# Will this change to a Trainium2 kernel pass its check?

The kernel runs 3 model parts in a row (whispd, granmoe, helium) on the 8 cores of one Trainium2 chip. It is written with Tile and Bass and kept as a source tree under src/, which a build step joins into one file. The check builds it, runs it in the instruction-level simulator with the race detector on, and compares the outputs with a reference. The source before the change passes.

## The change

~~~diff
--- a/src/schedule.py
+++ b/src/schedule.py
@@ -39,63 +39,67 @@
 def self_attention(k, index):
     t = k.t
     wait(k, k.pe, ("consts.pool", 1), ("consts.dve", 2))
+    warm.spin(k, 30, bank=3)
     norms.statistics(k, index)
     norms.normalize(k)
+    cross_kv.turned(k, 0, index)
+    cross_kv.lifted(k, 0)
     norms.first_gains(k)
     qkv.seed(k)
     biases.keys(k)
     norms.turn_in(k)
+    cross_kv.product_keys(k, 0, index)
+    cross_kv.keys_copied(k, 0)
+    cross_kv.product_values(k, 0, index)
+    cross_kv.values_copied(k, 0)
     qkv.queries(k, index)
     qkv.keys(k, index)
-    cross_kv.turned(k, 0, index)
-    cross_kv.lifted(k, 0)
+    qkv.values(k, index)
     self_attn.scores(k)
     self_attn.maxima(k)
     consts.below_keys(k, 0, 3)
-    qkv.values(k, index)
     self_attn.rows(k)
     biases.values(k)
     self_attn.shift(k)
-    cross_kv.product_keys(k, 0, index)
-    self_attn.mix(k)
-    cross_kv.keys_copied(k, 0)
     cross_kv.turned(k, 1, index)
     cross_kv.lifted(k, 1)
-    cross_kv.product_values(k, 0, index)
-    cross_kv.values_copied(k, 0)
+    self_attn.mix(k)
+    warm.spin(k, 8, bank=2)
     self_attn.turned(k)
     out_proj.gather(k, "heads", t.mix_t, t.mix_all, ("self.dve", 7))
     source_tiles(k, index)
     out_proj.project(k, "heads", index, "wo", 2, t.mix_all)
 def source_tiles(k, index):
-    for i in range(1, 5):
+    for i in range(1, 4):
         cross_kv.turned(k, i + 1, index)
         cross_kv.lifted(k, i + 1)
         cross_kv.product_keys(k, i, index)
         cross_kv.keys_copied(k, i)
         cross_kv.product_values(k, i, index)
         cross_kv.values_copied(k, i)
+        if i == 1:
+            consts.below_keys(k, 3, 7)
         if i == 2:
-            consts.below_keys(k, 3, 7)
             out_proj.seed_x(k, index)
-        if i == 3:
-            cross_kv.piece(k, 0)
-            consts.below_keys(k, 7, 12)
+    cross_kv.turned(k, 5, index)
+    cross_kv.lifted(k, 5)
+    cross_kv.piece(k, 0)
+    consts.below_keys(k, 7, 12)
     norms.other_gains(k)
 def cross_attention(k, index):
     t = k.t
+    cross_kv.product_keys(k, 4, index)
+    cross_kv.product_values(k, 4, index)
+    cross_q.seed(k)
+    norms.before_cross(k)
+    cross_kv.keys_copied(k, 4)
+    cross_kv.values_copied(k, 4)
     cross_kv.product_keys(k, 5, index)
+    cross_q.emit(k, index)
     cross_kv.product_values(k, 5, index)
-    cross_q.seed(k)
-    wait(k, k.pe, ("kv.vals", 5))
-    warm.spin(k, 6, bank=3)
-    norms.before_cross(k)
     cross_kv.keys_copied(k, 5)
     cross_kv.values_copied(k, 5)
     cross_kv.piece(k, 1)
-    cross_q.emit(k, index)
-    wait(k, k.pe, ("kv.keys", 10))
-    warm.spin(k, 8, bank=6)
     cross_attn.emit(k, lambda: out_proj.seed_bias(k))
     cross_attn.finish(k)
     out_proj.gather(k, "heads2", t.mix_t2, t.mix_all2, ("cross.mix_t", 1))
--- a/src/whispd/cross_kv.py
+++ b/src/whispd/cross_kv.py
@@ -9,7 +9,7 @@
 OWN = 6
 PIECES = ((0, 4), (4, 6))
 KEYS = (6, 5)
-VALUES = (3, 2, 3, 2, 3, 7)
+VALUES = (3, 2, 3, 2, 7, 7)
 def values(t, i):
     return t.values_c[:, i, 0 : HEADS * WIDE].rearrange("p (h e) -> p h e", h=HEADS)
 def turned(k, i, index):
@@ -34,7 +34,7 @@
     t, mem_t = k.t, k.t.mem_t[:, i % 2]
     if i == 0:
         need(k, k.pe, index, "wcv.0")
-    wait(k, k.pe, ("kv.vals", max(i - 1, 0)))
+    wait(k, k.pe, ("kv.vals", 5 if i == 5 else max(i - 1, 0)), ("kv.mem_t", 6 if i == 4 else i + 1))
     chain(k.pe, k.ps[VALUES[i]][:, 0:192], [(mem_t[:, c, :], t.wcv[:, c, :]) for c in range(6)], opens=True).then_inc(k.sem("kv.pv"), 1)
 def keys_copied(k, i):
     wait(k, k.dve, ("kv.pk", i + 1), ("bias.dve", 2))
--- a/src/whispd/loads.py
+++ b/src/whispd/loads.py
@@ -27,12 +27,12 @@
     mem = [Load(f"mem.{a}", k.t.mem[:, a:b, :], mem[:, a:b, :]) for a, b in ((0, 1), (1, 3), (3, 6))]
     return [
         Load("x", k.t.x[:], k.ins["whispd_x"].rearrange("(p r) d -> r p d", p=2)),
+        mem[0],
+        *_rows(k, "wck", "w_ck"),
+        *_rows(k, "wcv", "w_cv"),
         *_rows(k, "wq", "w_q"),
         *_rows(k, "wk", "w_k"),
         *_rows(k, "wv", "w_v"),
-        mem[0],
-        *_rows(k, "wck", "w_ck"),
-        *_rows(k, "wcv", "w_cv"),
         *mem[1:],
         *_rows(k, "wo", "w_o", 2),
         *_rows(k, "wcq", "w_cq"),
--- a/src/whispd/norms.py
+++ b/src/whispd/norms.py
@@ -28,6 +28,7 @@
     k.dve.wait_ge(k.sem("gains.dve"), 2)
     k.act.wait_ge(k.sem("gains.dve"), 2)
 def before_cross(k):
+    wait(k, k.pe, ("kv.vals", 4))
     prenorm.residual(k, "ln_c", residual(k, "heads"), _of(k, c.GAIN_C), _of(k, c.BIAS_C), 2, k.t.h_t[:, :, 0:96])
 def before_mlp(k):
     prenorm.residual(k, "ln_m", residual(k, "heads2"), _of(k, c.GAIN_M), _of(k, c.BIAS_M), 2, k.t.h_t[:, :, 0:96])
--- a/src/whispd/qkv.py
+++ b/src/whispd/qkv.py
@@ -35,6 +35,7 @@
 def values(k, index):
     t, pe, bank = k.t, k.pe, k.ps[3]
     need(k, pe, index, "wv.0")
+    wait(k, pe, ("kv.vals", 1))
     for j in range(2):
         last = chain(pe, bank[0:ROWS, j * 192 : j * 192 + 192], [(t.h_t[:, c, j * 96 : j * 96 + 96], t.wv[:, c, :]) for c in range(6)], opens=j == 0)
     last.then_inc(k.sem("qkv.pe"), 1)
~~~

## Review

The diff reorders src/schedule.py and moves PSUM banks in src/whispd/cross_kv.py. What do the turned, lifted, product and copied functions wait for and increment, and which banks do they use?

~~~text
$ cat -n src/whispd/cross_kv.py | sed -n '1,75p'
1	from src.common import exchange
2	from src.common.matmul import chain
3	from src.common.order import wait
4	from src.common.stream import need
5	from src.common.transpose import turn
6	from src.whispd import biases
7	from src.whispd.config import E, HEADS, WIDE
8	from src.whispd.qkv import pair_and_third
9	OWN = 6
10	PIECES = ((0, 4), (4, 6))
11	KEYS = (6, 5)
12	VALUES = (3, 2, 3, 2, 3, 7)
13	def values(t, i):
14	    return t.values_c[:, i, 0 : HEADS * WIDE].rearrange("p (h e) -> p h e", h=HEADS)
15	def turned(k, i, index):
16	    t = k.t
17	    need(k, k.pe, index, f"mem.{(0, 1, 1, 3, 3, 3)[i]}")
18	    wait(k, k.pe, ("kv.mem_t", i))
19	    turn(k.pe, [(k.pb[7][:, c * 128 : c * 128 + 128], t.mem[:, i, c:768:6]) for c in range(6)], t.ident).then_inc(k.sem("kv.turned"), 1)
20	def lifted(k, i):
21	    t = k.t
22	    wait(k, k.act, ("kv.turned", i + 1), ("kv.pv", max(i - 1, 0)))
23	    k.act.copy(out=t.mem_t[:, i % 2], in_=k.pb[7][:, 0:768].rearrange("p (c r) -> p c r", c=6)).then_inc(k.sem("kv.mem_t"), 1)
24	def product_keys(k, i, index):
25	    t, ps, mem_t = k.t, k.ps[KEYS[i % 2]], k.t.mem_t[:, i % 2]
26	    if i == 0:
27	        need(k, k.pe, index, "wck.0")
28	        wait(k, k.pe, ("bias.dve", 2))
29	    wait(k, k.pe, ("kv.keys", max(2 * i - 2, 0)), ("kv.mem_t", i + 1))
30	    for n, (out, cols) in enumerate(pair_and_third(ps, 128)):
31	        last = chain(k.pe, out, [(t.wck[:, c, cols], mem_t[:, c, :]) for c in range(6)], opens=n == 0)
32	    last.then_inc(k.sem("kv.pk"), 1)
33	def product_values(k, i, index):
34	    t, mem_t = k.t, k.t.mem_t[:, i % 2]
35	    if i == 0:
36	        need(k, k.pe, index, "wcv.0")
37	    wait(k, k.pe, ("kv.vals", max(i - 1, 0)))
38	    chain(k.pe, k.ps[VALUES[i]][:, 0:192], [(mem_t[:, c, :], t.wcv[:, c, :]) for c in range(6)], opens=True).then_inc(k.sem("kv.pv"), 1)
39	def keys_copied(k, i):
40	    wait(k, k.dve, ("kv.pk", i + 1), ("bias.dve", 2))
41	    biases.keys_out(k, k.t.keys_c[0:E, i], k.ps[KEYS[i % 2]], 0, 128, k.sem("kv.keys"))
42	def values_copied(k, i):
43	    wait(k, k.act, ("kv.pv", i + 1))
44	    by_head = k.ps[VALUES[i]][:, 0:192].rearrange("r (h e) -> r h e", h=HEADS)
45	    k.act.copy(out=values(k.t, i)[:, :, 0:E], in_=by_head).then_inc(k.sem("kv.vals"), 1)
46	def piece(k, n):
47	    t, (lo, hi) = k.t, PIECES[n]
48	    wait(k, k.pool, ("kv.keys", 2 * hi), ("kv.vals", hi))
49	    flat = lambda ap: ap.rearrange("p i h e -> p (i h e)")
50	    exchange.across_halves(k, f"kv.in{n}", [
51	        (flat(t.keys_c[0:E, OWN + lo : OWN + hi]), flat(t.keys_c[0:E, lo:hi])),
52	        tuple(t.values_c[:, a + lo : a + hi].rearrange("p i w -> p (i w)") for a in (OWN, 0)),
53	    ])
~~~

The functions of src/whispd/cross_kv.py use bank 7 for turned, banks 6 and 5 for keys, and banks 3, 2, 3, 2, 3, 7 for values; product_keys(0) waits for bias.dve 2. From the diff header, what is the old order in src/schedule.py, and which phases come before and after the moved calls?

~~~text
$ cat -n src/schedule.py | sed -n '1,80p'
1	from src.common import consts, exchange, stream, tables, vectors, warm
2	from src.common.order import wait
3	from src.granmoe import combine, experts, fold
4	from src.granmoe import loads as granmoe_loads
5	from src.granmoe import tokens as granmoe_tokens
6	from src.helium import attend, cache, output
7	from src.helium import loads as helium_loads
8	from src.helium import qkv as helium_qkv
9	from src.helium import tokens as helium_tokens
10	from src.whispd import biases, cross_attn, cross_kv, cross_q, handover, loads, mlp, norms, out_proj, qkv, self_attn
11	NORM = 18
12	def emit(k):
13	    early, late = granmoe_loads.weights(k)
14	    every = loads.weights(k) + early + helium_loads.caches(k) + late + helium_loads.weights(k)
15	    index = {load.name: i for i, load in enumerate(every)}
16	    enter(k, every)
17	    whispd(k, index)
18	    granmoe(k, index)
19	    helium(k, index)
20	    settle(k)
21	def enter(k, every):
22	    stream.issue(k, every, 0, 1)
23	    vectors.fetch(k, k.sp, "gain", loads.group(k, "gain"))
24	    stream.issue(k, every, 1)
25	    tables.logs(k)
26	    k.locate()
27	    vectors.fetch(k, k.pool, "keys", loads.group(k, "keys"))
28	    consts.emit(k)
29	    vectors.fetch(k, k.pool, "values", loads.group(k, "values"))
30	    exchange.meet(k)
31	    for name in ("cross", "mlp"):
32	        vectors.fetch(k, k.pool, name, loads.group(k, name))
33	    vectors.fetch(k, k.pool, "granmoe", granmoe_loads.vectors(k))
34	    vectors.fetch(k, k.pool, "helium", helium_loads.vectors(k))
35	def whispd(k, index):
36	    self_attention(k, index)
37	    cross_attention(k, index)
38	    feed_forward(k, index)
39	def self_attention(k, index):
40	    t = k.t
41	    wait(k, k.pe, ("consts.pool", 1), ("consts.dve", 2))
42	    norms.statistics(k, index)
43	    norms.normalize(k)
44	    norms.first_gains(k)
45	    qkv.seed(k)
46	    biases.keys(k)
47	    norms.turn_in(k)
48	    qkv.queries(k, index)
49	    qkv.keys(k, index)
50	    cross_kv.turned(k, 0, index)
51	    cross_kv.lifted(k, 0)
52	    self_attn.scores(k)
53	    self_attn.maxima(k)
54	    consts.below_keys(k, 0, 3)
55	    qkv.values(k, index)
56	    self_attn.rows(k)
57	    biases.values(k)
58	    self_attn.shift(k)
59	    cross_kv.product_keys(k, 0, index)
60	    self_attn.mix(k)
61	    cross_kv.keys_copied(k, 0)
62	    cross_kv.turned(k, 1, index)
63	    cross_kv.lifted(k, 1)
64	    cross_kv.product_values(k, 0, index)
65	    cross_kv.values_copied(k, 0)
66	    self_attn.turned(k)
67	    out_proj.gather(k, "heads", t.mix_t, t.mix_all, ("self.dve", 7))
68	    source_tiles(k, index)
69	    out_proj.project(k, "heads", index, "wo", 2, t.mix_all)
70	def source_tiles(k, index):
71	    for i in range(1, 5):
72	        cross_kv.turned(k, i + 1, index)
73	        cross_kv.lifted(k, i + 1)
74	        cross_kv.product_keys(k, i, index)
75	        cross_kv.keys_copied(k, i)
76	        cross_kv.product_values(k, i, index)
77	        cross_kv.values_copied(k, i)
78	        if i == 2:
79	            consts.below_keys(k, 3, 7)
80	            out_proj.seed_x(k, index)
~~~

The old source calls biases.keys at line 46, biases.values at line 57 and product_keys(0) at line 59, whereas the diff puts product_keys(0) and keys_copied(0) ahead of biases.values. Both wait for bias.dve 2. From the import of biases there: does biases.keys alone bring bias.dve to 2, and on which engine and bank?

~~~text
$ cat -n src/whispd/biases.py | sed -n '1,70p'
1	from src.common.kinds import ADD
2	from src.common.matmul import row
3	from src.common.order import wait
4	from src.whispd.config import B_CK, B_CV, B_K, B_V, E
5	def keys(k):
6	    t, dve, bank = k.t, k.dve, k.ps[6]
7	    for n, first in enumerate((B_CK, B_K)):
8	        for h in range(3):
9	            at, column = E if h == 1 else 0, 3 * n + h
10	            last = row(k.pe, bank[at : at + E, column : column + 1], t.rows[0:1, first + h * E : first + h * E + E], t.ones[0:1, 0:1], opens=column < 2)
11	    last.then_inc(k.sem("bias.pe"), 1)
12	    wait(k, dve, ("bias.pe", 1))
13	    by_head = bank[:, 0:6].rearrange("e (n h) -> e n h", n=2)
14	    for some, heads in ((slice(0, E), slice(0, 3, 2)), (slice(E, 2 * E), slice(1, 2))):
15	        dve.tensor_copy(out=t.k_bias[some, :, heads], in_=by_head[some, :, heads]).then_inc(k.sem("bias.dve"), 1)
16	def values(k):
17	    t, bank = k.t, k.ps[1]
18	    wait(k, k.pe, ("vec.values", 48))
19	    for n, first in enumerate((B_CV, B_V)):
20	        last = row(k.pe, bank[:, 192 * n : 192 * n + 192], t.ones[0:1, 0:128], t.rows[0:1, first : first + 192], opens=n == 0)
21	    last.then_inc(k.sem("bias.pe"), 1)
22	    wait(k, k.dve, ("bias.pe", 2))
23	    k.dve.tensor_copy(out=t.v_bias[:].rearrange("p n v -> p (n v)"), in_=bank[:, 0:384]).then_inc(k.sem("bias.dve"), 1)
24	def keys_out(k, out, bank, n, width, sem):
25	    t, dve = k.t, k.dve
26	    both = bank[0:E, 0 : 2 * width].rearrange("e (h r) -> e h r", h=2)
27	    wide = t.k_bias[0:E, n, 0:3:2].rearrange("e (h o) -> e h o", o=1).broadcast_to([E, 2, width])
28	    dve.tensor_tensor(out=out[:, 0:3:2, :], in0=both, in1=wide, op=ADD).then_inc(sem, 1)
29	    dve.tensor_scalar(out=out[:, 1, :], in0=bank[E : 2 * E, 0:width], scalar1=t.k_bias[E : 2 * E, n, 1:2], scalar2=None, op0=ADD).then_inc(sem, 1)
~~~

The diff hunk of src/whispd/norms.py and the calls norms.turn_in and first_gains of src/schedule.py lead here: which banks and waits do the norm phases use?

~~~text
$ cat -n src/whispd/norms.py | sed -n '1,45p'
1	from src.common import prenorm
2	from src.common.order import wait
3	from src.common.stream import need
4	from src.whispd import config as c
5	from src.whispd.out_proj import residual
6	def _of(k, first):
7	    return k.t.gains[:, first : first + 6]
8	def _tiles(k):
9	    return [[(k.t.x[:, i, lo : lo + 384], lo, []) for lo in (0, 384)] for i in range(2)]
10	def statistics(k, index):
11	    need(k, k.dve, index, "x")
12	    prenorm.statistics(k, "ln_a", _tiles(k))
13	def normalize(k):
14	    prenorm.normalize(k, "ln_a", _tiles(k))
15	def first_gains(k):
16	    t = k.t
17	    k.dve.wait_ge(k.sem("vec.gain"), 32)
18	    k.dve.tensor_copy(out=t.gains[:, 0:12], in_=t.gains_in[:, 0:12]).then_inc(k.sem("gains.dve"), 1)
19	def turn_in(k):
20	    t = k.t
21	    k.dve.wait_ge(k.sem("gains.dve"), 1)
22	    k.act.wait_ge(k.sem("gains.dve"), 1)
23	    ready = [[("ln_a.dve", 8 + 2 * i), ("consts.pool", 1)] for i in range(2)]
24	    prenorm.transposed(k, "ln_a", 2, _of(k, c.GAIN_A), _of(k, c.BIAS_A), 2, t.h_t, ready)
25	def other_gains(k):
26	    wait(k, k.dve, ("vec.cross", 48), ("vec.mlp", 80))
27	    k.dve.tensor_copy(out=k.t.gains[:, 12:36], in_=k.t.gains_in[:, 12:36]).then_inc(k.sem("gains.dve"), 1)
28	    k.dve.wait_ge(k.sem("gains.dve"), 2)
29	    k.act.wait_ge(k.sem("gains.dve"), 2)
30	def before_cross(k):
31	    prenorm.residual(k, "ln_c", residual(k, "heads"), _of(k, c.GAIN_C), _of(k, c.BIAS_C), 2, k.t.h_t[:, :, 0:96])
32	def before_mlp(k):
33	    prenorm.residual(k, "ln_m", residual(k, "heads2"), _of(k, c.GAIN_M), _of(k, c.BIAS_M), 2, k.t.h_t[:, :, 0:96])
~~~

In src/whispd/biases.py lines 14-15 two copies in biases.keys bring bias.dve to 2 before biases.values, so that early wait has its increments ahead of it. In src/whispd/norms.py turn_in and before_cross lead to prenorm. Which banks, engines and semaphore waits does prenorm use for the transposes?

~~~text
$ cat -n src/common/prenorm.py | sed -n '1,80p'
1	from src.common.kinds import ADD, FN, MUL, SUB
2	from src.common.order import wait
3	from src.common.transpose import turn
4	EPS = 1e-5
5	def statistics(k, name, tiles):
6	    t, d = k.t, k.sem(name + ".dve")
7	    for i, tile in enumerate(tiles):
8	        for j, (src, _, waits) in enumerate(tile):
9	            wait(k, k.dve, *waits)
10	            k.dve.bn_stats(out=t.ln_stats[:, i, j, :], in_=src).then_inc(d, 1)
11	        k.dve.wait_ge(d, 3 * i + 2)
12	        k.dve.bn_aggr(out=t.ln_mean[:, i, :], in_=t.ln_stats[:, i].rearrange("p a b -> p (a b)")).then_inc(d, 1)
13	        rstd(k, name, i)
14	def rstd(k, name, i):
15	    t, a = k.t, k.sem(name + ".act")
16	    wait(k, k.act, (name + ".dve", 3 * i + 3))
17	    k.act.activation(out=t.ln_rstd[:, i : i + 1], in_=t.ln_mean[:, i, 1:2], func=FN.Ln, bias=EPS).then_inc(a, 1)
18	    k.act.wait_ge(a, 2 * i + 1)
19	    k.act.activation(out=t.ln_rstd[:, i : i + 1], in_=t.ln_rstd[:, i : i + 1], func=FN.Exp, scale=-0.5).then_inc(a, 1)
20	def normalize(k, name, tiles):
21	    t, d = k.t, k.sem(name + ".dve")
22	    for i, tile in enumerate(tiles):
23	        k.dve.wait_ge(k.sem(name + ".act"), 2 * i + 2)
24	        for src, first, _ in tile:
25	            xn = t.xn[:, i, first : first + src.shape[-1]]
26	            k.dve.tensor_scalar(out=xn, in0=src, scalar1=t.ln_mean[:, i, 0:1], scalar2=t.ln_rstd[:, i : i + 1], op0=SUB, op1=MUL).then_inc(d, 1)
27	def normalize_banks(k, name, tile):
28	    t, d = k.t, k.sem(name + ".dve")
29	    (one, _, _), (two, first, _) = tile
30	    k.dve.wait_ge(k.sem(name + ".act"), 2)
31	    k.dve.scalar_tensor_tensor(out=t.ln_shift[:], in0=t.ln_mean[:, 0, 0:1], scalar=-1.0, in1=t.ln_rstd[:, 0:1], op0=MUL, op1=MUL).then_inc(d, 1)
32	    k.dve.tensor_scalar(out=t.xn[:, 0, 0:first], in0=one, scalar1=t.ln_mean[:, 0, 0:1], scalar2=t.ln_rstd[:, 0:1], op0=SUB, op1=MUL).then_inc(d, 1)
33	    wait(k, k.act, (name + ".dve", 4))
34	    k.act.activation(out=t.xn[:, 0, first:768], in_=two, func=FN.Identity, scale=t.ln_rstd[:, 0:1], bias=t.ln_shift[:, 0:1]).then_inc(k.sem(name + ".act"), 1)
35	def transposed(k, name, m, gain, bias, bank, out, ready_at):
36	    t, rows = k.t, 96 * m
37	    for i in range(m):
38	        wait(k, k.pe, *ready_at[i])
39	        for part in (0, 1):
40	            dst = k.pb[bank + part]
41	            last = turn(k.pe, [(dst[:, c * rows + i * 96 : c * rows + i * 96 + 96], t.xn[:, i, 3 * part + c : 768 : 6]) for c in range(3)], t.ident)
42	            if i == m - 1:
43	                last.then_inc(k.sem(name + ".pe"), 1)
44	    k.dve.wait_ge(k.sem(name + ".pe"), 1)
45	    for c in range(3):
46	        src = k.pb[bank][:, c * rows : (c + 1) * rows]
47	        k.dve.tensor_scalar(out=out[:, c, :], in0=src, scalar1=gain[:, c : c + 1], scalar2=bias[:, c : c + 1], op0=MUL, op1=ADD).then_inc(k.sem(name + ".lo"), 1)
48	    k.act.wait_ge(k.sem(name + ".pe"), 2)
49	    for c in range(3, 6):
50	        src = k.pb[bank + 1][:, (c - 3) * rows : (c - 2) * rows]
51	        k.act.activation(out=out[:, c, :], in_=src, func=FN.Identity, scale=gain[:, c : c + 1], bias=bias[:, c : c + 1]).then_inc(k.sem(name + ".hi"), 1)
52	def residual(k, name, tile, gain, bias, bank, out):
53	    statistics(k, name, [tile])
54	    normalize_banks(k, name, tile)
55	    transposed(k, name, 1, gain, bias, bank, out, [[(name + ".dve", 5), (name + ".act", 3)]])
56	ORDER = (0, 3, 1, 4, 2, 5)
57	def ready(k, engine, name, c):
58	    engine.wait_ge(k.sem(name + (".lo" if c < 3 else ".hi")), c % 3 + 1)
~~~

prenorm.py lines 38-51 put the turn_in transposes into pb banks 2 and 3, and the Activation engine reads bank 3 at line 51, counting ln_a.hi. The diff puts product_values(0), bank 3, behind turn_in, with only product_keys(0) and keys_copied(0) between them. From the qkv hunk: do the later queries, keys and values wait for ln_a.hi, and which banks and waits do they use?

~~~text
$ cat -n src/whispd/qkv.py | sed -n '1,60p'
1	from src.common.kinds import ds
2	from src.common.matmul import chain, row
3	from src.common.order import wait
4	from src.common.prenorm import ORDER, ready
5	from src.common.stream import need
6	from src.whispd import biases
7	from src.whispd.config import B_Q, E, ROWS
8	def pair_and_third(bank, n):
9	    return ((bank[:, 0:n], slice(0, 2 * E)), (bank[0:E, n : 2 * n], slice(2 * E, 3 * E)))
10	def seed(k):
11	    wait(k, k.pe, ("vec.keys", 48))
12	    for i, (out, cols) in enumerate(pair_and_third(k.ps[4], ROWS)):
13	        row(k.pe, out, k.t.rows[0:1, B_Q + cols.start : B_Q + cols.stop], k.t.ones[0:1, 0:ROWS], opens=i == 0)
14	def queries(k, index):
15	    t, act, bank = k.t, k.sem("qkv.act"), k.ps[4]
16	    need(k, k.pe, index, "wq.0")
17	    mine = ds(k.at.pe_rows, ROWS)
18	    for out, cols in pair_and_third(bank, ROWS):
19	        for c in ORDER:
20	            if cols.start == 0:
21	                ready(k, k.pe, "ln_a", c)
22	            last = chain(k.pe, out, [(t.wq[:, c, cols], t.h_t[:, c, mine])])
23	    last.then_inc(k.sem("qkv.pe"), 1)
24	    k.act.wait_ge(k.sem("qkv.pe"), 1)
25	    k.act.copy(out=t.queries[0:E, 0:3:2, :], in_=bank[0:E, 0 : 2 * ROWS].rearrange("e (h q) -> e h q", h=2)).then_inc(act, 1)
26	    k.act.copy(out=t.queries[0:E, 1, :], in_=bank[E : 2 * E, 0:ROWS]).then_inc(act, 1)
27	def keys(k, index):
28	    t, pe = k.t, k.pe
29	    need(k, pe, index, "wk.0")
30	    for i, (out, cols) in enumerate(pair_and_third(k.ps[2], 2 * ROWS)):
31	        last = chain(pe, out, [(t.wk[:, c, cols], t.h_t[:, c, :]) for c in range(6)], opens=i == 0)
32	    last.then_inc(k.sem("qkv.pe"), 1)
33	    wait(k, k.dve, ("qkv.pe", 2), ("bias.dve", 2))
34	    biases.keys_out(k, t.keys[0:E], k.ps[2], 1, 2 * ROWS, k.sem("qkv.dve"))
35	def values(k, index):
36	    t, pe, bank = k.t, k.pe, k.ps[3]
37	    need(k, pe, index, "wv.0")
38	    for j in range(2):
39	        last = chain(pe, bank[0:ROWS, j * 192 : j * 192 + 192], [(t.h_t[:, c, j * 96 : j * 96 + 96], t.wv[:, c, :]) for c in range(6)], opens=j == 0)
40	    last.then_inc(k.sem("qkv.pe"), 1)
41	    k.act.wait_ge(k.sem("qkv.pe"), 3)
42	    k.act.copy(out=t.values[:, :, :, 0:E], in_=bank[0:ROWS, 0:384].rearrange("r (j h e) -> r j h e", j=2, h=3)).then_inc(k.sem("qkv.act"), 1)
~~~

The bank 3 overlap of the turn_in read and product_values(0) is open. From the names pb, ps, wait and spin in the diff and the printed files: where are the pb and ps views made, and where are wait, need, turn and spin defined?

~~~text
$ grep -rnE '(\.pb\b *=|\.ps\b *=|"pb"|"ps"|def (wait|need|spin|turn|chain|row|issue|ready)\(|psum|PSUM|ln_a|"kv\.(pv|vals|mem_t|keys)")' src
src/main.py:16:    with slab, banks as psum:
src/main.py:17:        k = Context(tc, ins, psum, shared.PLACES + whispd_plan.PLACES + granmoe_plan.PLACES + helium_plan.PLACES)
src/schedule.py:90:    wait(k, k.pe, ("kv.vals", 5))
src/schedule.py:97:    wait(k, k.pe, ("kv.keys", 10))
src/common/transpose.py:1:def turn(pe, blocks, ident):
src/common/warm.py:1:def spin(k, count, bank=7):
src/common/arena.py:26:def banks(psum):
src/common/arena.py:27:    wide = psum[:, :].bitcast(BF16)
src/common/arena.py:28:    f32 = [psum[:, 512 * b : 512 * (b + 1)] for b in range(8)]
src/common/arena.py:34:        nc.psum_tensor("banks", [128, 8 * 512], F32),
src/common/stream.py:9:def issue(k, loads, first=0, end=None):
src/common/stream.py:19:def need(k, engine, index, name):
src/common/order.py:1:def wait(k, engine, *conditions):
src/common/matmul.py:1:def chain(pe, out, pairs, opens=False):
src/common/matmul.py:6:def row(pe, out, ones, bias, opens=False):
src/common/context.py:4:    def __init__(self, tc, ins, psum, placings):
src/common/context.py:9:        self.ps, self.pb = arena.banks(psum)
src/common/prenorm.py:57:def ready(k, engine, name, c):
src/whispd/cross_attn.py:17:        wait(k, k.pe, *(((("cq.act", 2), ("kv.keys", 8), ("consts.below", 12)), (("kv.keys", 12),), ())[j]))
src/whispd/cross_attn.py:40:    wait(k, k.pe, ("cross.exp", u - 1) if u >= 2 else ("kv.vals", 6))
src/whispd/cross_kv.py:18:    wait(k, k.pe, ("kv.mem_t", i))
src/whispd/cross_kv.py:22:    wait(k, k.act, ("kv.turned", i + 1), ("kv.pv", max(i - 1, 0)))
src/whispd/cross_kv.py:23:    k.act.copy(out=t.mem_t[:, i % 2], in_=k.pb[7][:, 0:768].rearrange("p (c r) -> p c r", c=6)).then_inc(k.sem("kv.mem_t"), 1)
src/whispd/cross_kv.py:29:    wait(k, k.pe, ("kv.keys", max(2 * i - 2, 0)), ("kv.mem_t", i + 1))
src/whispd/cross_kv.py:37:    wait(k, k.pe, ("kv.vals", max(i - 1, 0)))
src/whispd/cross_kv.py:38:    chain(k.pe, k.ps[VALUES[i]][:, 0:192], [(mem_t[:, c, :], t.wcv[:, c, :]) for c in range(6)], opens=True).then_inc(k.sem("kv.pv"), 1)
src/whispd/cross_kv.py:41:    biases.keys_out(k, k.t.keys_c[0:E, i], k.ps[KEYS[i % 2]], 0, 128, k.sem("kv.keys"))
src/whispd/cross_kv.py:43:    wait(k, k.act, ("kv.pv", i + 1))
src/whispd/cross_kv.py:45:    k.act.copy(out=values(k.t, i)[:, :, 0:E], in_=by_head).then_inc(k.sem("kv.vals"), 1)
src/whispd/cross_kv.py:48:    wait(k, k.pool, ("kv.keys", 2 * hi), ("kv.vals", hi))
src/whispd/qkv.py:21:                ready(k, k.pe, "ln_a", c)
src/whispd/norms.py:12:    prenorm.statistics(k, "ln_a", _tiles(k))
src/whispd/norms.py:14:    prenorm.normalize(k, "ln_a", _tiles(k))
src/whispd/norms.py:23:    ready = [[("ln_a.dve", 8 + 2 * i), ("consts.pool", 1)] for i in range(2)]
src/whispd/norms.py:24:    prenorm.transposed(k, "ln_a", 2, _of(k, c.GAIN_A), _of(k, c.BIAS_A), 2, t.h_t, ready)
src/granmoe/tokens.py:8:def ready(k, engine, slot):
src/helium/loads.py:2:READ_OUT = (("kv.pv", 6),)
~~~

In qkv.py line 21 PE waits for ln_a.hi through ready in queries, which the diff places after product_values(0); cross_kv.py printed no such wait. The grep pointed to src/common/order.py, arena.py and stream.py. Does wait add anything hidden or drop any pair, which could order the bank 3 accesses?

~~~text
$ cat -n src/common/order.py | sed -n '1,30p'
1	def wait(k, engine, *conditions):
2	    for name, count in conditions:
3	        engine.wait_ge(k.sem(name), count)
~~~

From the same grep, src/common/stream.py defines issue and need. Does need on wcv.0 depend on an Activation count?

~~~text
$ cat -n src/common/stream.py | sed -n '1,35p'
1	RING, TRICKLE = 8, 3
2	class Load:
3	    def __init__(self, name, dst, src, after=(), trickle=False):
4	        self.name, self.dst, self.src, self.after, self.trickle = name, dst, src, after, trickle
5	def slot(k, i):
6	    return k.sem(f"stream.{i % RING}")
7	def complete(k, engine, i):
8	    engine.wait_ge(slot(k, i), 16 * (i // RING + 1))
9	def issue(k, loads, first=0, end=None):
10	    for i, load in list(enumerate(loads))[first:end]:
11	        for name, count in load.after:
12	            k.sp.wait_ge(k.sem(name), count)
13	        ahead = i - (TRICKLE if load.trickle else RING)
14	        if ahead >= 0:
15	            complete(k, k.sp, ahead)
16	        if load.trickle and i >= RING:
17	            complete(k, k.sp, i - RING)
18	        k.sp.dma_start(out=load.dst, in_=load.src).then_inc(slot(k, i), 16)
19	def need(k, engine, index, name):
20	    complete(k, engine, index[name])
~~~

The diff moves turned(1) and lifted(1) ahead of self_attn.mix and adds a spin in bank 2 before self_attn.turned. Which banks do scores, maxima, rows, shift, mix and turned use, and what do they wait for?

~~~text
$ cat -n src/whispd/self_attn.py | sed -n '1,80p'
1	from src.common import softmax
2	from src.common.kinds import ds
3	from src.common.matmul import chain
4	from src.common.order import wait
5	from src.common.transpose import turn
6	from src.whispd.config import E, HEADS, ROWS, SCALE, WIDE
7	SHIFTED = (4, 2)
8	def scores(k):
9	    t, ps, pe = k.t, k.ps, k.pe
10	    ident = t.ident[0:ROWS, 0:ROWS]
11	    wait(k, pe, ("consts.pool", 3), ("consts.dve", 3), ("qkv.act", 2), ("qkv.dve", 2))
12	    for bank, heads in ((4, (0, 1)), (2, (2,))):
13	        n = len(heads)
14	        wide = t.mask[:, ds(k.at.pe_mask, 192)].rearrange("q (o r) -> q o r", o=1).broadcast_to([ROWS, n, 192])
15	        chain(pe, ps[bank][0:ROWS, 0 : n * 192].rearrange("q (h r) -> q h r", h=n), [(ident, wide)], opens=True)
16	        for i, h in enumerate(heads):
17	            last = chain(pe, ps[bank][0:ROWS, i * 192 : i * 192 + 192], [(t.queries[:, h, :], t.keys[:, h, :])])
18	        last.then_inc(k.sem("self.pe"), 1)
19	def maxima(k):
20	    t, ps = k.t, k.ps
21	    done, dve = k.sem("self.pe"), k.sem("self.dve")
22	    k.dve.wait_ge(done, 1)
23	    softmax.negated_max(k.dve, t.neg[:, 0:2], ps[4][0:ROWS, 0:384].rearrange("q (h r) -> q h r", h=2)).then_inc(dve, 1)
24	    k.dve.wait_ge(done, 2)
25	    softmax.negated_max(k.dve, t.neg[:, 2:3], ps[2][0:ROWS, 0:192]).then_inc(dve, 1)
26	def rows(k):
27	    t, ps, pe = k.t, k.ps, k.pe
28	    done = k.sem("self.pe")
29	    wait(k, pe, ("self.dve", 2))
30	    for h in range(HEADS):
31	        last = softmax.max_row(pe, ps[5][E : E + 1, h * 96 : h * 96 + 96], t.neg[:, h : h + 1], t.ident)
32	    last.then_inc(done, 1)
33	    k.act.wait_ge(done, 3)
34	    k.act.copy(out=t.queries[E : E + 1], in_=ps[5][E : E + 1, 0:288].rearrange("e (h q) -> e h q", h=3)).then_inc(k.sem("self.act"), 1)
35	def shift(k):
36	    t, ps, pe = k.t, k.ps, k.pe
37	    done = k.sem("self.pe")
38	    strip = t.mask_t[:].rearrange("r j q -> r (j q)")
39	    for j, bank in enumerate(SHIFTED):
40	        hidden = strip[:, ds(k.at.pe_mask + 96 * j, 96)].rearrange("r (o q) -> r o q", o=1).broadcast_to([ROWS, HEADS, 96])
41	        chain(pe, ps[bank][0:ROWS, 0:288].rearrange("r (h q) -> r h q", h=3), [(t.ident[0:ROWS, 0:ROWS], hidden)], opens=True)
42	    wait(k, pe, ("self.act", 1))
43	    for j, bank in enumerate(SHIFTED):
44	        for h in range(HEADS):
45	            last = chain(pe, ps[bank][0:ROWS, h * 96 : h * 96 + 96], [(t.keys[:, h, j * 96 : j * 96 + 96], t.queries[:, h, :])])
46	        last.then_inc(done, 1)
47	        k.act.wait_ge(done, 4 + j)
48	        softmax.weights(k.act, t.probs[:, j, :], ps[bank][0:ROWS, 0:288], SCALE).then_inc(k.sem("self.act"), 1)
49	def mix(k):
50	    t, ps, pe = k.t, k.ps, k.pe
51	    done = k.sem("self.pe")
52	    wait(k, pe, ("qkv.act", 3))
53	    for j in range(2):
54	        wait(k, pe, ("self.act", 2 + j))
55	        for h in range(HEADS):
56	            last = chain(pe, ps[5][0:ROWS, h * WIDE : h * WIDE + WIDE], [(t.probs[:, j, h * 96 : h * 96 + 96], t.values[:, j, h, :])], opens=j == 0 and h == 0)
57	    last.then_inc(done, 1)
58	    wait(k, k.dve, ("self.pe", 6), ("bias.dve", 3))
59	    mixed = ps[5][0:ROWS, 0 : HEADS * WIDE].rearrange("q (h e) -> q h e", h=HEADS)
60	    softmax.divide(k.dve, t.mixed[:].rearrange("q (h e) -> q h e", h=HEADS), mixed, t.inverse[:], k.sem("self.dve"), 2, t.v_bias[0:ROWS, 1, :])
61	def turned(k):
62	    t, done = k.t, k.sem("self.pe")
63	    wait(k, k.pe, ("self.dve", 6))
64	    turn(k.pe, [(k.pb[4][0:32, j * 96 : j * 96 + 96], t.mixed[:, j:192:6]) for j in range(6)], t.ident).then_inc(done, 1)
65	    k.dve.wait_ge(done, 7)
66	    k.dve.tensor_copy(out=t.mix_t[:], in_=k.pb[4][0:32, 0:576]).then_inc(k.sem("self.dve"), 1)
~~~

In order.py wait only emits wait_ge per pair; in stream.py need waits for DMA counts, so neither printed helper waits for ln_a.hi. The grep pointed to src/common/arena.py lines 26-34. Do pb[3] and ps[3] name the same bytes of one PSUM bank?

~~~text
$ cat -n src/common/arena.py | sed -n '1,45p'
1	import math
2	from types import SimpleNamespace
3	from concourse import mybir
4	from src.common.kinds import BF16, F32, width
5	FIRST, END = 16512, 229344
6	REGIONS = {}
7	_at = 0
8	for _name, _size in (("stream", 59904), ("experts", 98304), ("consts", 12800), ("state", 41824)):
9	    REGIONS[_name] = (_at, _size)
10	    _at += _size
11	assert FIRST + _at <= END, FIRST + _at
12	def lay(region, start, rows):
13	    out, at = [], start
14	    for name, shape, dtype in rows:
15	        size = math.prod(shape[1:]) * width(dtype)
16	        out.append((name, shape, dtype, region, at))
17	        at += -(-size // 32) * 32
18	    assert at <= REGIONS[region][1], (region, start, at)
19	    return out, at
20	def place(nc, placings):
21	    t = SimpleNamespace()
22	    for name, shape, dtype, region, at in placings:
23	        tensor = nc.alloc_sbuf_tensor_at(name, list(shape), dtype, offset=FIRST + REGIONS[region][0] + at)
24	        setattr(t, name, tensor)
25	    return t
26	def banks(psum):
27	    wide = psum[:, :].bitcast(BF16)
28	    f32 = [psum[:, 512 * b : 512 * (b + 1)] for b in range(8)]
29	    b16 = [wide[:, 1024 * b : 1024 * (b + 1)] for b in range(8)]
30	    return f32, b16
31	def slab(nc):
32	    return (
33	        nc.sbuf_tensor("slab", [128, END - FIRST], mybir.dt.uint8),
34	        nc.psum_tensor("banks", [128, 8 * 512], F32),
35	    )
~~~

The same grep pointed to src/common/matmul.py, whose chain is called in product_values. Does chain itself emit any wait before the first write of bank 3?

~~~text
$ cat -n src/common/matmul.py | sed -n '1,20p'
1	def chain(pe, out, pairs, opens=False):
2	    last = None
3	    for i, (lhs_t, rhs) in enumerate(pairs):
4	        last = pe.matmul(out, lhsT=lhs_t, rhs=rhs, start=opens and i == 0, stop=i == len(pairs) - 1, skip_group_check=True)
5	    return last
6	def row(pe, out, ones, bias, opens=False):
7	    return chain(pe, out, [(ones, bias)], opens)
8	def split(width, piece=512):
9	    return [(a, min(width, a + piece)) for a in range(0, width, piece)]
~~~

arena.py 26-30 makes pb[3] a BF16 view of the same bank as ps[3], and matmul.py 1-5 emits no wait. The turn_in read at prenorm.py 51 and the product_values(0) write at cross_kv.py 38 therefore meet in bank 3 with no printed wait between them. What does the check report?

## Verdict

1. The change moves product_keys(0) and product_values(0) from behind queries to behind norms.turn_in and ahead of queries.
2. Bank 3: prenorm.py 39-41 transposes part 1 into pb[3]; the Activation engine reads 576 BF16 columns (3 c times 192 rows) at lines 49-51, counting ln_a.hi. cross_kv.py 38 writes ps[3][:, 0:192], 768 bytes of that range. arena.py 26-30 makes both the same bank.
3. Before, queries stood ahead on PE, and qkv.py 21 waited for every ln_a.hi count.
4. Now PE meets need on wcv.0, bias.dve 2, kv.keys 0, kv.vals 0 and kv.mem_t 1. bias.dve is counted by DVE (biases.py 15). kv.mem_t 1 comes from lifted(0), which is emitted ahead of the Activation reads of turn_in. stream.py 7-8 counts DMA. order.py and matmul.py add nothing. The write can overtake the read: this hazard likely fires.
5. Early bias wait: biases.py 14-15 reaches 2 in biases.keys, so it does not block; bank 6 is guarded by it.
6. Later bank 3: the added kv.vals 1 in qkv.values orders it behind values_copied(0).
7. Values 4 in bank 7 waits for kv.mem_t 6, after the lifted(5) read; values 5 waits for kv.vals 5. These are closed.
8. Open: cross_q, out_proj and warm.spin, whose code was not read, and before_cross, which uses pb[2] and pb[3] (norms.py 31, prenorm.py 39-41) and was not traced further. They weigh less than step 4, which likely is reported as a data race.

Forecast: data race.

## The check

~~~text
tile_stack_whispd_granmoe_helium.py: 46 modules, 1621 lines
E   concourse.bass_interp.WorkerRaceCondition: Worker process crashed during simulation: 1 (exit code 1), 2 (exit code 1), 3 (exit code 1), 4 (exit code 1), 5 (exit code 1), 6 (exit code 1), 7 (exit code 1), 8 (exit code 1)
E   Worker 1 raised bass_rust.PsumBankConflict: PSUM bank conflict (core 0): PE WRITE(banks) and the earlier Activation READ(banks) both use PSUM bank 3, partitions 0-31, and nothing orders them: the earlier instruction is Activation instruction #7 and engine PE is only synchronized with Activation instructions through #5. Two engines may not access one 2048-byte PSUM bank within the same 32-partition quadrant at the same time, reads included and whether or not their bytes overlap (here partitions 0-127 on Activation and 0-127 on PE): the bank is one single-ported RAM per partition and the hardware does not arbitrate. On trn2 the NEFF runs to completion and NRT reports TRAINIUM_NC_ERROR_TYPE_PSUM_COLLISION (NRT_EXEC_COMPLETED_WITH_ERR, code 1004), a colliding read can return corrupted data and a colliding Activation or DVE write is mostly dropped; measured for every pairing of a PE write, an Activation read or write and a DVE read or write in one block, clean across quadrants and across banks. Order the two with a semaphore wait, or put them on different banks. (neuron-cc's scheduler
E   Prior Instruction I-594 : ACT Activation out=[dt.bfloat16@timed_kernel/h_t_122_set+768:[[1152, 128], [1, 192]]] in=[dt.bfloat16@banks_set+3264:[[8192, 128], [1, 192]], dt.float32@timed_kernel/gains_117_set+10:[[36, 128], [1, 1]], dt.float32@timed_kernel/gains_117_set+4:[[36, 128], [1, 1]], 0] func=ActivationFunctionType.Identity  update:S[ln_a.hi]++1 layer=timed_kernel
E   Current Instruction I-619 :  PE Matmult wait:S[kv.mem_t]>=1 out=[dt.float32@banks_set+1536:[[4096, 128], [1, 192]]] in=[dt.bfloat16@timed_kernel/wcv_109_set:[[1152, 128], [1, 192]], dt.bfloat16@timed_kernel/mem_t_140_set:[[1536, 128], [1, 128]]] start_tensor_calc=True stop_tensor_calc=False tile_size=(128, 128) tile_position=(0, 0)  layer=timed_kernel
E   Prior READ AP: PhysicalAccessPattern(ap=[[8192, 128], [1, 192]], offset=3264, dtype=dt.bfloat16, dynamic_ap_info=None, memref='banks', memsetref='banks_set', shape_register=None, bass_ap=None)
E   Current WRITE AP: PhysicalAccessPattern(ap=[[4096, 128], [1, 192]], offset=1536, dtype=dt.float32, dynamic_ap_info=None, memref='banks', memsetref='banks_set', shape_register=None, bass_ap=None)
E   Prior Instruction Traceback:
E     File "test_sim_stack_whispd_granmoe_helium.py", line 1161, in test_tile_stack_whispd_granmoe_helium
E       _rtest()
E     File "test_sim_stack_whispd_granmoe_helium.py", line 867, in test_tile_stack_whispd_granmoe_helium
E       _ret = tile_stack_whispd_granmoe_helium_kernel(tc, ins, outs)
E     File "src/main.py:19, in tile_stack_whispd_granmoe_helium_kernel
E       schedule__emit(k)
E     File "src/schedule.py:17, in schedule__emit
E       schedule__whispd(k, index)
E     File "src/schedule.py:36, in schedule__whispd
E       schedule__self_attention(k, index)
E     File "src/schedule.py:50, in schedule__self_attention
E       whispd_norms__turn_in(k)
E     File "src/whispd/norms.py:24, in whispd_norms__turn_in
E       common_prenorm__transposed(k, "ln_a", 2, whispd_norms___of(k, whispd_config__GAIN_A), whispd_norms___of(k, whispd_config__BIAS_A), 2, t.h_t, ready)
E     File "src/common/prenorm.py:51, in common_prenorm__transposed
E       k.act.activation(out=out[:, c, :], in_=src, func=common_kinds__FN.Identity, scale=gain[:, c : c + 1], bias=bias[:, c : c + 1]).then_inc(k.sem(name + ".hi"), 1)
E   Current Instruction Traceback:
E     File "test_sim_stack_whispd_granmoe_helium.py", line 1161, in test_tile_stack_whispd_granmoe_helium
E       _rtest()
E     File "test_sim_stack_whispd_granmoe_helium.py", line 867, in test_tile_stack_whispd_granmoe_helium
E       _ret = tile_stack_whispd_granmoe_helium_kernel(tc, ins, outs)
E     File "src/main.py:19, in tile_stack_whispd_granmoe_helium_kernel
E       schedule__emit(k)
E     File "src/schedule.py:17, in schedule__emit
E       schedule__whispd(k, index)
E     File "src/schedule.py:36, in schedule__whispd
E       schedule__self_attention(k, index)
E     File "src/schedule.py:53, in schedule__self_attention
E       whispd_cross_kv__product_values(k, 0, index)
E     File "src/whispd/cross_kv.py:38, in whispd_cross_kv__product_values
E       common_matmul__chain(k.pe, k.ps[whispd_cross_kv__VALUES[i]][:, 0:192], [(mem_t[:, c, :], t.wcv[:, c, :]) for c in range(6)], opens=True).then_inc(k.sem("kv.pv"), 1)
E     File "src/common/matmul.py:4, in common_matmul__chain
E       last = pe.matmul(out, lhsT=lhs_t, rhs=rhs, start=opens and i == 0, stop=i == len(pairs) - 1, skip_group_check=True)
E   (The other workers' errors are in this exception's `raised`, and on stderr.)
1 failed
~~~

## Finding the cause

The run stopped on bank 3: the PE write of product_values(0) is ordered with Activation through kv.mem_t 1, while the ln_a.hi reads of prenorm.py 51 are later. Which lines of src/whispd take banks by number or by the ps and pb lists, as users that a cure must also leave ordered?

~~~text
$ grep -rnE 'ps\[|pb\[|bank|BANK' src/whispd
src/whispd/cross_attn.py:15:    bank = k.ps[2 + n % RING]
src/whispd/cross_attn.py:22:    chain(k.pe, bank[0:ROWS, :].rearrange("q (i r) -> q i r", i=4), [(t.queries_c[:, h, :], t.keys_c[:, 4 * j : 4 * j + 4, h, :])], opens=True).then_inc(k.sem("cross.s"), 1)
src/whispd/cross_attn.py:25:    softmax.negated_max(k.dve, t.neg9[:, at : at + 1], bank[0:ROWS, :]).then_inc(k.sem("cross.max"), 1)
src/whispd/cross_attn.py:32:    src = k.ps[4][E : E + 1, h * 96 : h * 96 + 96]
src/whispd/cross_attn.py:36:    k.act.copy(out=k.t.queries_c[E : E + 1, h, :], in_=k.ps[4][E : E + 1, h * 96 : h * 96 + 96]).then_inc(k.sem("cross.row"), 1)
src/whispd/cross_attn.py:39:    bank = k.ps[SHIFTED[u % 2]]
src/whispd/cross_attn.py:43:        last = k.pe.matmul(bank[:, i * 96 : i * 96 + 96], lhsT=t.keys_c[:, 4 * j + i, h, :], rhs=t.queries_c[:, h, :], start=i == 0, stop=True, skip_group_check=True)
src/whispd/cross_attn.py:47:    softmax.weights(k.act, out, bank[:, 0:384].rearrange("r (i q) -> r i q", i=4), SCALE).then_inc(k.sem("cross.exp"), 1)
src/whispd/cross_attn.py:53:        last = chain(k.pe, k.ps[6][0:ROWS, h * WIDE : h * WIDE + WIDE], [(t.probs_c[:, h, i, :], values(t, i)[:, h, :])], opens=h == 0 and i == 0)
src/whispd/cross_attn.py:62:            warm.spin(k, 4, bank=6)
src/whispd/cross_attn.py:85:    mixed = k.ps[6][0:ROWS, 0 : HEADS * WIDE].rearrange("q (h e) -> q h e", h=HEADS)
src/whispd/cross_attn.py:88:    turn(k.pe, [(k.pb[2][0:32, j * 96 : j * 96 + 96], t.mixed[:, j:192:6]) for j in range(6)], t.ident).then_inc(k.sem("cross.turned"), 1)
src/whispd/cross_attn.py:90:    k.dve.tensor_copy(out=t.mix_t2[:], in_=k.pb[2][0:32, 0:576]).then_inc(k.sem("cross.mix_t"), 1)
src/whispd/cross_q.py:9:    for i, (out, cols) in enumerate(pair_and_third(k.ps[4], 96)):
src/whispd/cross_q.py:12:    t, ps = k.t, k.ps[4]
src/whispd/cross_q.py:21:    k.act.copy(out=t.queries_c[0:E, 0:3:2, :], in_=ps[0:E, 0:192].rearrange("e (h q) -> e h q", h=2)).then_inc(k.sem("cq.act"), 1)
src/whispd/cross_q.py:22:    k.act.copy(out=t.queries_c[0:E, 1, :], in_=ps[E : 2 * E, 0:96]).then_inc(k.sem("cq.act"), 1)
src/whispd/cross_kv.py:19:    turn(k.pe, [(k.pb[7][:, c * 128 : c * 128 + 128], t.mem[:, i, c:768:6]) for c in range(6)], t.ident).then_inc(k.sem("kv.turned"), 1)
src/whispd/cross_kv.py:23:    k.act.copy(out=t.mem_t[:, i % 2], in_=k.pb[7][:, 0:768].rearrange("p (c r) -> p c r", c=6)).then_inc(k.sem("kv.mem_t"), 1)
src/whispd/cross_kv.py:25:    t, ps, mem_t = k.t, k.ps[KEYS[i % 2]], k.t.mem_t[:, i % 2]
src/whispd/cross_kv.py:38:    chain(k.pe, k.ps[VALUES[i]][:, 0:192], [(mem_t[:, c, :], t.wcv[:, c, :]) for c in range(6)], opens=True).then_inc(k.sem("kv.pv"), 1)
src/whispd/cross_kv.py:41:    biases.keys_out(k, k.t.keys_c[0:E, i], k.ps[KEYS[i % 2]], 0, 128, k.sem("kv.keys"))
src/whispd/cross_kv.py:44:    by_head = k.ps[VALUES[i]][:, 0:192].rearrange("r (h e) -> r h e", h=HEADS)
src/whispd/handover.py:23:    warm.spin(k, 14, bank=4)
src/whispd/handover.py:26:    for bank, lo, hi in HALVES:
src/whispd/handover.py:27:        chain(k.pe, k.ps[2 + bank][0:OWN, 0 : hi - lo], [(t.fold24[:], t.slices[:, lo:hi])], opens=True).then_inc(k.sem("hand.pe"), 1)
src/whispd/handover.py:29:    k.act.copy(out=t.own[:, 0:512], in_=k.ps[2][0:OWN, :]).then_inc(k.sem("hand.act"), 1)
src/whispd/handover.py:31:    k.dve.tensor_copy(out=t.own[:, 512:768], in_=k.ps[3][0:OWN, 0:256]).then_inc(k.sem("hand.dve"), 1)
src/whispd/mlp.py:13:    for bank, lo, hi in HALVES:
src/whispd/mlp.py:14:        row(k.pe, k.ps[6 + bank][0:ROWS, 0 : hi - lo], t.quarter[0:1, 0:96], t.rows[0:1, B_DOWN + lo : B_DOWN + hi], opens=True)
src/whispd/mlp.py:16:    return k.ps[4 + m // 3][:, m % 3 * 96 : m % 3 * 96 + 96]
src/whispd/mlp.py:31:        k.act.activation(out=t.hid_t[:, 3 * i : 3 * i + 3, :], in_=k.ps[4 + i][:, 0:288].rearrange("f (m q) -> f m q", m=3), func=FN.Gelu_apprx_tanh).then_inc(k.sem("mlp.act"), 1)
src/whispd/mlp.py:34:    for bank, lo, hi in HALVES:
src/whispd/mlp.py:35:        k.act.mul(k.t.quarter_x[:, lo:hi], k.ps[bank][0:ROWS, 0 : hi - lo], 0.25).then_inc(k.sem("mlp.quarter"), 1)
src/whispd/mlp.py:40:    for bank, lo, hi in HALVES:
src/whispd/mlp.py:43:            last = chain(k.pe, k.ps[6 + bank][0:ROWS, 0 : hi - lo], [(t.hid_t[:, m, :], t.wdown[:, m, lo:hi])])
src/whispd/mlp.py:45:    for bank, lo, hi in HALVES:
src/whispd/mlp.py:46:        wait(k, k.dve, ("mlp.down", bank + 1), ("mlp.quarter", bank + 1))
src/whispd/mlp.py:47:        k.dve.tensor_tensor(out=t.part[:, lo:hi], in0=k.ps[6 + bank][0:ROWS, 0 : hi - lo], in1=t.quarter_x[:, lo:hi], op=ADD).then_inc(k.sem("mlp.part"), 1)
src/whispd/biases.py:6:    t, dve, bank = k.t, k.dve, k.ps[6]
(83 lines in all)
~~~

The cure likely waits for a count of ln_a.hi on PE, whose increments come from prenorm.py 51, one per c of 3 to 5. How are the .hi semaphores named, cleared or waited for elsewhere in src, so that the count 3 means those three reads?

~~~text
$ grep -rnE '\.hi\b|\.hi"|ln_a|def sem|transposed\(|clear|sems' src
src/common/context.py:10:        self._sems = {}
src/common/context.py:11:    def sem(self, name):
src/common/context.py:12:        if name not in self._sems:
src/common/context.py:13:            self._sems[name] = self.tc.alloc_semaphore(name, fresh=True)
src/common/context.py:14:        return self._sems[name]
src/common/prenorm.py:35:def transposed(k, name, m, gain, bias, bank, out, ready_at):
src/common/prenorm.py:51:        k.act.activation(out=out[:, c, :], in_=src, func=FN.Identity, scale=gain[:, c : c + 1], bias=bias[:, c : c + 1]).then_inc(k.sem(name + ".hi"), 1)
src/common/prenorm.py:55:    transposed(k, name, 1, gain, bias, bank, out, [[(name + ".dve", 5), (name + ".act", 3)]])
src/common/prenorm.py:58:    engine.wait_ge(k.sem(name + (".lo" if c < 3 else ".hi")), c % 3 + 1)
src/whispd/qkv.py:21:                ready(k, k.pe, "ln_a", c)
src/whispd/norms.py:12:    prenorm.statistics(k, "ln_a", _tiles(k))
src/whispd/norms.py:14:    prenorm.normalize(k, "ln_a", _tiles(k))
src/whispd/norms.py:23:    ready = [[("ln_a.dve", 8 + 2 * i), ("consts.pool", 1)] for i in range(2)]
src/whispd/norms.py:24:    prenorm.transposed(k, "ln_a", 2, _of(k, c.GAIN_A), _of(k, c.BIAS_A), 2, t.h_t, ready)
src/granmoe/tokens.py:9:    wait(k, engine, ("moe.lo", max(slot, 1)) if slot < 3 else ("moe.hi", slot - 2))
src/granmoe/tokens.py:29:        k.act.activation(out=t.h_m[:, slot, :], in_=src, func=FN.Copy, scale=t.moe_gain[:, slot : slot + 1]).then_inc(k.sem("moe.hi"), 1)
~~~

Those lines show prenorm.py 51 as the place that counts name.hi, a fresh semaphore from context.py 13, and the ln_a call at norms.py 24; three reads give count 3. The bank list was cut at 40 of 83 lines, so other bank users stay unproved. Does the check pass with PE waiting for ln_a.hi 3?

The message is PsumBankConflict: the PE matmul of product_values(0), cross_kv.py 38, writes bank 3 while the Activation read of turn_in, prenorm.py 51, may still read it. The new order in src/schedule.py emits product_values(0) at line 53, behind turn_in at line 50 and ahead of qkv.queries. PE has by then waited for kv.mem_t 1, an Activation increment of lifted(0) that stands before the three ln_a.hi reads, and for DVE and DMA counts. Before the change, qkv.queries made PE wait for ln_a.hi up to 3 (qkv.py 21, prenorm.py 58) before product_values(0). The moved call lost that order.

~~~diff
--- a/src/whispd/cross_kv.py
+++ b/src/whispd/cross_kv.py
@@ -34,6 +34,7 @@
     t, mem_t = k.t, k.t.mem_t[:, i % 2]
     if i == 0:
         need(k, k.pe, index, "wcv.0")
+        wait(k, k.pe, ("ln_a.hi", 3))
     wait(k, k.pe, ("kv.vals", 5 if i == 5 else max(i - 1, 0)), ("kv.mem_t", 6 if i == 4 else i + 1))
     chain(k.pe, k.ps[VALUES[i]][:, 0:192], [(mem_t[:, c, :], t.wcv[:, c, :]) for c in range(6)], opens=True).then_inc(k.sem("kv.pv"), 1)
 def keys_copied(k, i):
~~~

The bank 3 conflict likely disappears, because PE then waits for the last of the three Activation reads. The reads depend on ln_a.pe, counted before product_values(0), so no cycle is expected. The check likely passes, with the bank users that were not read as the remaining risk.

~~~text
tile_stack_whispd_granmoe_helium.py: 46 modules, 1622 lines
Relative error of output 0 in the simulator: 4.685e-03
Relative error of output 1 in the simulator: 5.063e-03
Relative error of output 2 in the simulator: 6.052e-03
1 passed
~~~

## Why

In the changed src/schedule.py, product_values(0) comes after norms.turn_in and before qkv.queries. Its PE matmul at src/whispd/cross_kv.py:38 writes PSUM bank 3, which the Activation reads at src/common/prenorm.py:51 use through pb[3]. PE had waited for kv.mem_t 1, counted by lifted(0) ahead of those reads, but not for ln_a.hi. The check raised PsumBankConflict on such a read and that write, with PE synchronized with Activation only through #5 and the read at #7. With ("ln_a.hi", 3) awaited before the matmul, and nothing else altered, the check passed.

In the source before the change and in the version that passed, PE waited for ln_a.hi 3 before product_values(0) wrote bank 3, through qkv.queries or its own wait; the version without that wait ahead of the write failed.

Read before the verdict: src/whispd/cross_kv.py:1-75, src/schedule.py:1-80, src/whispd/biases.py:1-70, src/whispd/norms.py:1-45, src/common/prenorm.py:1-80, src/whispd/qkv.py:1-60, src/common/order.py:1-30, src/common/stream.py:1-35, src/whispd/self_attn.py:1-80, src/common/arena.py:1-45, src/common/matmul.py:1-20.
